# Will this change to a Trainium2 kernel pass its check?

The kernel runs 3 model parts in a row (pythia1b, helium, granmoe) on the 8 cores of one Trainium2 chip. It is written with Tile and Bass and kept as a source tree under src/, which a build step joins into one file. The check builds it, runs it in the instruction-level simulator with the race detector on, and compares the outputs with a reference. The source before the change passes.

## The change

~~~diff
--- a/src/common/exchange.py
+++ b/src/common/exchange.py
@@ -62,4 +62,20 @@
     return name, [(_slot(k.a[rows]), k.a[piece][:, n, :])], after
 def _slot(rows):
     return lambda rank: rows[:, rank * OWN : (rank + 1) * OWN]
+def beacon(k, name, order, *after):
+    sems = [k.tc.alloc_semaphore(f"beacon_{name}_{r}") for r in range(CORES)]
+    for arm in k.pool.switch_core_id(n=NODE_CORES):
+        rank = arm.logical % CORES
+        root = PhysicalAddress.from_phys(logical_to_physical_core_id(arm.logical - rank))
+        mask = get_dma_mask_from_physical(arm.pa.phys, root.phys)
+        mask &= -mask
+        for mark in after:
+            k.pool.wait_ge(mark.sem, mark.value)
+        k.pool.remote_sem_update(sems[rank], k.beacon_sent, root.pnc, root.rid, mask)
+        if rank:
+            for r in range(CORES):
+                k.pool.sem_inc(sems[r], 1)
+    for r in order:
+        k.pool.wait_ge(sems[r], 1)
+        k.pool.nop()
 
--- a/src/schedule.py
+++ b/src/schedule.py
@@ -44,6 +44,8 @@
     k.stream.feed(g_load.projections(k) + g_load.past(k, "k_past", "k_past"))
     prompt.front(k)
     prompt.projections(k)
+    k.beacon_sent = k.tc.alloc_semaphore("beacon_sent")
+    exchange.beacon(k, "m1", (4, 0, 1, 5, 2, 6, 3, 7), k.k_filled)
     up = h_load.up_low(k) + h_load.up_high(k)
     k.stream.feed(h_load.gate(k) + up[:1], k.k_filled)
     prompt.attention_and_up(k)
@@ -52,8 +54,10 @@
     second.up_first_half(k, second.EARLY)
     prompt.down_second_half(k)
     exchange.scatter_parts(k, "part_b", "send_b", "recv_b", *k.parts_b)
+    exchange.beacon(k, "m2", (4, 0, 1, 5, 2, 6, 3, 7))
     second.turn_keys(k)
     exchange.signal(k, "turned", k.keys_read)
+    exchange.beacon(k, "arrb", (4, 0, 1, 5, 2, 6, 3, 7), exchange.arrival(k, "part_b"))
     k.stream.feed(up[1:2], arrival(k, "part_b"), exchange.sent(k, "part_b"))
     prepare.repeat_keys(k)
     k.folded_b = finish.fold(k, 1, "b", 4)
@@ -61,12 +65,14 @@
     second.up_first_half(k, second.LATE)
     k.stream.feed(up[2:] + h_load.down(k), arrival(k, "y"), exchange.sent(k, "y"), k.up_done)
     second.down_first_half(k)
+    exchange.beacon(k, "arry", (4, 0, 1, 5, 2, 6, 3, 7), exchange.arrival(k, "y"))
     exchange.scatter_parts(k, "part_a", "send_a", "recv_a", *k.parts_a)
     k.stream.feed(g_load.past(k, "v_past", "v_stage") + g_load.output(k), arrival(k, "part_a"), exchange.sent(k, "part_a"))
 def layer_two(k):
     h_body.gate_and_up(k)
     exchange.to_root(k, [exchange.rows_job(k, "rows_b", "piece_b", "rows_b", k.piece_b[1], arrival(k, "part_a"))])
     exchange.signal(k, "gated", k.gate_up_done)
+    exchange.beacon(k, "gated2", (4, 0, 1, 5, 2, 6, 3, 7))
     h_body.down_first(k)
     exchange.gather(k, "x", k.a["send_x"], k.a["recv_x"], k.shared, k.parts_cleared)
     h_body.down_lane(k, 0)
@@ -77,6 +83,7 @@
     exchange.scatter_lane(k, "part_h1", "send_h", 1, "recv_h1", *k.parts_h)
     k.piece_a = rows_from_tiles(k, "own_a", "piece_a", 3, "act", k.folded_a)
     exchange.to_root(k, [exchange.rows_job(k, "rows_a", "piece_a", "rows_a", k.piece_a[1])])
+    exchange.beacon(k, "arrx", (4, 0, 1, 5, 2, 6, 3, 7), arrival(k, "x"))
 def layer_three(k):
     g_body.decode(k)
     z = ("z", [(lambda rank: k.a["recv_z"][:, rank, :], k.a["g_part"])], (k.part_z,))
~~~

## Review

The diff adds a function beacon to src/common/exchange.py, which sends remote_sem_update to a root core and then waits on one semaphore per rank. This look reads the whole of src/common/exchange.py, which the first hunk names: how do the existing functions there send, mask, wait and clear, and which names does the file import?

~~~text
$ cat -n src/common/exchange.py | sed -n '1,66p'
1	from concourse.libnrt import PhysicalAddress
2	from concourse.replica_groups import get_dma_mask_from_physical, logical_to_physical_core_id
3	from src.common.order import Mark
4	from src.common.shapes import CORES, OWN
5	NODE_CORES, ALL_ENGINES = 128, 16
6	class Port:
7	    def __init__(self, k, name):
8	        self.arrived, self.sent = (k.tc.alloc_semaphore(f"{kind}_{name}") for kind in ("arrived", "sent"))
9	        self.total, self.own = 0, k.pool.remote_dma_broadcast_local_sem_inc
10	def _open(k, name, after):
11	    port = k.ports[name] = Port(k, name)
12	    k.hold(k.pool, *after)
13	    return port
14	def _send(k, name, out, in_, after, **pattern):
15	    port = _open(k, name, after)
16	    inst = k.pool.remote_dma_broadcast_einops(out, in_, port.arrived, port.sent, **pattern)
17	    port.total = inst.ins.remote_sem_inc()
18	def to_root(k, jobs):
19	    ports = [Port(k, name) for name, _, _ in jobs]
20	    for arm in k.pool.switch_core_id(n=NODE_CORES):
21	        rank = arm.logical % CORES
22	        root = PhysicalAddress.from_phys(logical_to_physical_core_id(arm.logical - rank))
23	        mask = get_dma_mask_from_physical(arm.pa.phys, root.phys)
24	        for port, (_, transfers, after) in zip(ports, jobs):
25	            for mark in after:
26	                k.pool.wait_ge(mark.sem, mark.value)
27	            for to, source in transfers:
28	                k.pool.remote_dma(to(rank), source, port.arrived, port.sent, root.pnc, root.rid, mask)
29	            if rank:
30	                k.pool.sem_inc(port.arrived, sum(_engines(r) for r in range(CORES)) * len(transfers))
31	            if _engines(rank) < ALL_ENGINES:
32	                k.pool.sem_inc(port.sent, (ALL_ENGINES - _engines(rank)) * len(transfers))
33	        assert mask.bit_count() == _engines(rank)
34	    for port, (name, transfers, _) in zip(ports, jobs):
35	        port.total, port.own = sum(_engines(r) for r in range(CORES)) * len(transfers), ALL_ENGINES * len(transfers)
36	        k.ports[name] = port
37	def all_sent(k):
38	    for name in k.ports:
39	        k.hold(k.pool, sent(k, name))
40	def _engines(rank):
41	    return ALL_ENGINES if rank < CORES // 2 else 8
42	def arrival(k, name):
43	    return Mark(k.ports[name].arrived, k.ports[name].total, None)
44	def sent(k, name):
45	    return Mark(k.ports[name].sent, k.ports[name].own, None)
46	def signal(k, name, *after):
47	    port = _open(k, name, after)
48	    inst = k.pool.remote_sem_update_broadcast(port.arrived, port.sent)
49	    port.total = inst.ins.remote_sem_inc()
50	def flat(ap):
51	    return ap.rearrange("p a b -> p (a b)")
52	def scatter_parts(k, name, send, recv, *after):
53	    _send(k, name, k.a[recv], flat(k.a[send]), after, rearrange="R p (S f) -> S p R f")
54	def scatter_lane(k, name, send, lane, recv, *after):
55	    tiles = k.a[send].rearrange("p (i j) t -> p j i t", j=2)[:, lane]
56	    _send(k, name, k.a[recv], tiles, after, rearrange="R p S t -> S p R t")
57	def gather(k, name, mine, every, *after):
58	    _send(k, name, every, mine, after, repeat="R p f -> S p R f")
59	def rows_job(k, name, piece, rows, *after):
60	    return name, [(_slot(k.a[rows][:, n]), k.a[piece][:, n, :]) for n in range(2)], after
61	def half_rows_job(k, name, piece, n, rows, *after):
62	    return name, [(_slot(k.a[rows]), k.a[piece][:, n, :])], after
63	def _slot(rows):
64	    return lambda rank: rows[:, rank * OWN : (rank + 1) * OWN]
~~~

exchange.py showed to_root as the model for beacon: it also waits inside each arm, sends to the root and lets non-root ranks increment arrived themselves; _open calls k.hold for its marks, and Mark is imported from src/common/order.py. No clear appears in the file. This look follows that import: what are Mark and hold, and how does a Mark become a wait on an engine?

~~~text
$ cat -n src/common/order.py | sed -n '1,70p'
1	from typing import NamedTuple
2	ENGINES = ("pe", "act", "dve", "pool", "sp")
3	class Mark(NamedTuple):
4	    sem: object
5	    value: int
6	    section: str | None
7	class Count:
8	    def __init__(self, k, name, step=1):
9	        self.k, self.sem, self.step, self.value = k, k.tc.alloc_semaphore(name), step, 0
10	    def mark(self, inst):
11	        inst.then_inc(self.sem, self.step)
12	        self.value += self.step
13	        return self.now()
14	    def now(self):
15	        return Mark(self.sem, self.value, self.k.section.name)
16	class Bank:
17	    def __init__(self, number):
18	        self.number, self.free = number, ()
19	class Section:
20	    def __init__(self, k, name, ends):
21	        self.k, self.name, self.ends, self.finished = k, name, ends, {}
22	    def finish(self, names, *marks):
23	        for name in names.split():
24	            self.finished[name] = marks
25	    def __enter__(self):
26	        k = self.k
27	        assert k.section is None
28	        k.section, k.seen = self, {}
29	        for count in k.all_counts():
30	            count.value = 0
31	        for bank in k.banks:
32	            bank.free = ()
33	        k.a.touched.clear()
34	        k.loaded.clear()
35	        self.done = {}
36	        k.tc.no_sync_barrier()
37	        self.critical = k.tc.tile_critical(name=self.name, done=self.done)
38	        self.critical.__enter__()
39	        return self
40	    def __exit__(self, kind, value, trace):
41	        k = self.k
42	        if kind is None:
43	            self.list_done()
44	        k.section = None
45	        stop = self.critical.__exit__(kind, value, trace)
46	        if kind is None:
47	            k.tc.no_sync_barrier()
48	        return stop
49	    def list_done(self):
50	        k = self.k
51	        ends = [k.counts[name].now() for name in self.ends if k.counts[name].value]
52	        lists = {(m.sem, m.value): [] for marks in self.finished.values() for m in marks}
53	        free = {f"bank{b.number}": b.free for b in k.banks}
54	        for name in sorted(k.a.touched):
55	            marks = self.finished.get(name) or free.get(name) or ends
56	            for mark in marks:
57	                assert mark.section == self.name, f"{name}: finished at a mark of section {mark.section}"
58	                lists.setdefault((mark.sem, mark.value), []).append(k.a.whole(name))
59	        for c in k.all_counts():
60	            if c.value:
61	                lists.setdefault((c.sem, c.value), [])
62	        self.done.update(lists)
63	def hold(k, engine, marks):
64	    for mark in marks:
65	        if mark is None:
66	            continue
67	        assert mark.section in (None, k.section.name), f"a mark of section {mark.section} is waited for in {k.section.name}"
68	        key = (id(engine), id(mark.sem))
69	        if k.seen.get(key, 0) < mark.value:
70	            engine.wait_ge(mark.sem, mark.value)
~~~

order.py showed that a Mark names a semaphore, a value and a section; Section.__enter__ resets every count to 0, and hold refuses a mark of another section, a check that beacon skips by calling wait_ge itself. This look follows the second diff file, src/schedule.py: where do the sections begin and end around the six beacons, and where is k_filled set?

~~~text
$ cat -n src/schedule.py | sed -n '1,80p'
1	from src.common import consts, exchange, store, vectors
2	from src.common.exchange import arrival
3	from src.common.fold import rows_from_tiles
4	from src.granmoe import body as g_body
5	from src.granmoe import finish as g_finish
6	from src.granmoe import load as g_load
7	from src.granmoe import prepare, project
8	from src.helium import body as h_body
9	from src.helium import load as h_load
10	from src.pythia1b import finish, load, prompt, second
11	def run(k):
12	    with k.open("constants", ends=("pool",)):
13	        consts.emit(k)
14	        prepare.constants(k)
15	    with k.open("stack") as section:
16	        layer_one(k)
17	        layer_two(k)
18	        layer_three(k)
19	        section.finish("w_o w_down", k.down_a_done)
20	        section.finish("x w_v w_q w_k h_a h_m", k.up_done)
21	        section.finish("w_gate", k.gate_up_done)
22	        store.rows_landed(k, section, "rows_b", "rows_b", exchange.sent(k, "part_h1"))
23	        section.finish("rows_a", k.piece_a[1])
24	    store.prompt_rows(k, 1, "rows_b")
25	    with k.open("rows") as section:
26	        store.rows_landed(k, section, "rows_a", "rows_a")
27	    store.prompt_rows(k, 0, "rows_a")
28	    with k.open("final"):
29	        g_finish.fold(k, 1)
30	        exchange.all_sent(k)
31	    store.decoded(k)
32	    for n in range(2):
33	        with k.open(f"last{n}") as section:
34	            store.rows_landed(k, section, f"rows_h{n}", f"rows_h{n}")
35	        store.helium_rows(k, n)
36	def layer_one(k):
37	    for sp_half, act_half in zip(load.prompt(k, 0), load.prompt(k, 1)):
38	        k.stream.load(k.sp, *sp_half)
39	        k.stream.load(k.act, *act_half)
40	    vectors.load_gains(k)
41	    vectors.load_small(k)
42	    k.stream.feed(load.projections(k) + load.up(k) + load.out(k))
43	    vectors.load_rest(k)
44	    k.stream.feed(g_load.projections(k) + g_load.past(k, "k_past", "k_past"))
45	    prompt.front(k)
46	    prompt.projections(k)
47	    up = h_load.up_low(k) + h_load.up_high(k)
48	    k.stream.feed(h_load.gate(k) + up[:1], k.k_filled)
49	    prompt.attention_and_up(k)
50	    k.hold(k.pool, k.softmax_done)
51	    project.clear(k)
52	    second.up_first_half(k, second.EARLY)
53	    prompt.down_second_half(k)
54	    exchange.scatter_parts(k, "part_b", "send_b", "recv_b", *k.parts_b)
55	    second.turn_keys(k)
56	    exchange.signal(k, "turned", k.keys_read)
57	    k.stream.feed(up[1:2], arrival(k, "part_b"), exchange.sent(k, "part_b"))
58	    prepare.repeat_keys(k)
59	    k.folded_b = finish.fold(k, 1, "b", 4)
60	    exchange.gather(k, "y", exchange.flat(k.a["own_b"]), k.a["recv_y"], k.folded_b, arrival(k, "turned"))
61	    second.up_first_half(k, second.LATE)
62	    k.stream.feed(up[2:] + h_load.down(k), arrival(k, "y"), exchange.sent(k, "y"), k.up_done)
63	    second.down_first_half(k)
64	    exchange.scatter_parts(k, "part_a", "send_a", "recv_a", *k.parts_a)
65	    k.stream.feed(g_load.past(k, "v_past", "v_stage") + g_load.output(k), arrival(k, "part_a"), exchange.sent(k, "part_a"))
66	def layer_two(k):
67	    h_body.gate_and_up(k)
68	    exchange.to_root(k, [exchange.rows_job(k, "rows_b", "piece_b", "rows_b", k.piece_b[1], arrival(k, "part_a"))])
69	    exchange.signal(k, "gated", k.gate_up_done)
70	    h_body.down_first(k)
71	    exchange.gather(k, "x", k.a["send_x"], k.a["recv_x"], k.shared, k.parts_cleared)
72	    h_body.down_lane(k, 0)
73	    exchange.scatter_lane(k, "part_h0", "send_h", 0, "recv_h0", *k.parts_h, arrival(k, "gated"))
74	    k.values_made = [prepare.sort_values(k, engine, lane) for engine, lane in (("dve", 0), ("dve", 1), ("act", 2))]
75	    h_body.down_lane(k, 1)
76	    k.values_made.append(prepare.sort_values(k, "act", 3))
77	    exchange.scatter_lane(k, "part_h1", "send_h", 1, "recv_h1", *k.parts_h)
78	    k.piece_a = rows_from_tiles(k, "own_a", "piece_a", 3, "act", k.folded_a)
79	    exchange.to_root(k, [exchange.rows_job(k, "rows_a", "piece_a", "rows_a", k.piece_a[1])])
80	def layer_three(k):
~~~

schedule.py showed that all beacons lie in section "stack", that a wait on every port's sent semaphore follows at line 30 over k.ports, and that beacon_sent is no port; it did not show where k_filled is set. Two risks open: beacon_sent is never waited for, and 49 semaphores are added. This look follows remote_sem_update and alloc_semaphore from the diff: where does the library define them?

~~~text
$ grep -rnE 'def (remote_sem_update|alloc_semaphore|_alloc_semaphore|free_semaphore|sem_inc|sem_clear|clear_semaphores|remote_dma|remote_dma_broadcast_local_sem_inc|remote_sem_inc|switch_core_id|get_dma_mask_from_physical|no_sync_barrier|tile_critical)\b' lib/concourse
(library or docs, not printed)
~~~

The library defines remote_sem_update at lib/concourse/tile.py line 1217 and remote_dma at 1108, with core stubs at bass_core_rust.pyi 242 and 255, and alloc_semaphore at tile_rust.pyi 734. This look follows the first of them: what does the Tile method remote_sem_update require of its arguments, what does it increment locally and remotely, and does it register the outstanding local semaphore?

~~~text
$ cat -n lib/concourse/tile.py | sed -n '1195,1265p'
(library or docs, not printed)
~~~

That method belongs to a collective object that forwards to nc.gpsimd.remote_sem_update; these lines do not settle what becomes of a local semaphore that is left unwaited. This look follows to bass_core_rust.pyi line 255, which the grep named: what positional arguments, completion rule and end-of-program demands does the engine's remote_sem_update state?

~~~text
$ cat -n lib/concourse/bass_core_rust.pyi | sed -n '238,317p'
(library or docs, not printed)
~~~

The stub shows that remote_sem_update takes a semaphore for the peer, one for the sender, pid, routing id and mask, plus an optional allocation-barrier wait that beacon does not give; end-of-program demands were not stated. This look follows k_filled, alloc_semaphore and that barrier over all of src/: where is k_filled marked, who allocates or clears semaphores, and does any handshake precede the first send?

~~~text
$ grep -rnE 'k_filled|keys_read|parts_b\b|alloc_semaphore|sem_clear|barrier|handshake|all_sent|sem_inc|remote_|switch_core_id|clear_sem|k\.ports' src
src/schedule.py:30:        exchange.all_sent(k)
src/schedule.py:48:    k.stream.feed(h_load.gate(k) + up[:1], k.k_filled)
src/schedule.py:54:    exchange.scatter_parts(k, "part_b", "send_b", "recv_b", *k.parts_b)
src/schedule.py:56:    exchange.signal(k, "turned", k.keys_read)
src/common/order.py:9:        self.k, self.sem, self.step, self.value = k, k.tc.alloc_semaphore(name), step, 0
src/common/order.py:36:        k.tc.no_sync_barrier()
src/common/order.py:47:            k.tc.no_sync_barrier()
src/common/exchange.py:8:        self.arrived, self.sent = (k.tc.alloc_semaphore(f"{kind}_{name}") for kind in ("arrived", "sent"))
src/common/exchange.py:9:        self.total, self.own = 0, k.pool.remote_dma_broadcast_local_sem_inc
src/common/exchange.py:11:    port = k.ports[name] = Port(k, name)
src/common/exchange.py:16:    inst = k.pool.remote_dma_broadcast_einops(out, in_, port.arrived, port.sent, **pattern)
src/common/exchange.py:17:    port.total = inst.ins.remote_sem_inc()
src/common/exchange.py:20:    for arm in k.pool.switch_core_id(n=NODE_CORES):
src/common/exchange.py:28:                k.pool.remote_dma(to(rank), source, port.arrived, port.sent, root.pnc, root.rid, mask)
src/common/exchange.py:30:                k.pool.sem_inc(port.arrived, sum(_engines(r) for r in range(CORES)) * len(transfers))
src/common/exchange.py:32:                k.pool.sem_inc(port.sent, (ALL_ENGINES - _engines(rank)) * len(transfers))
src/common/exchange.py:36:        k.ports[name] = port
src/common/exchange.py:37:def all_sent(k):
src/common/exchange.py:38:    for name in k.ports:
src/common/exchange.py:43:    return Mark(k.ports[name].arrived, k.ports[name].total, None)
src/common/exchange.py:45:    return Mark(k.ports[name].sent, k.ports[name].own, None)
src/common/exchange.py:48:    inst = k.pool.remote_sem_update_broadcast(port.arrived, port.sent)
src/common/exchange.py:49:    port.total = inst.ins.remote_sem_inc()
src/pythia1b/project.py:27:    k.hold(k.dve, k.k_filled, k.biases_made)
src/pythia1b/prompt.py:32:    k.k_filled = k.done("pe", last)
src/pythia1b/prompt.py:69:    k.parts_b = (k.now("act"), k.now("dve"))
src/granmoe/prepare.py:25:    k.keys_read = k.done("pe", last)
src/granmoe/prepare.py:26:    return k.keys_read
~~~

k_filled is marked at prompt.py line 32 on pe; neither sem_clear nor handshake is named in src, and all_sent in exchange.py (lines 37-39) waits only for entries of k.ports. So beacon_sent lacks a wait in these lines. This look follows that semaphore into the docs: what do they say of a sender's semaphore left unwaited at the program's end, of semaphore limits, or of races in semaphore increments?

~~~text
$ grep -rnE '[Ss]emaphore.*(race|end of|clear|reset|limit|256|reuse|unwaited|never waited|in flight|exit)|local_sem|remote_sem_update|(program|kernel) (ends?|may end)|still in flight' docs
(library or docs, not printed)
~~~

The docs gave 256 semaphores per core at 00-overview.md line 102 and rules on sections in 02-tile.md; no listed line decided what happens to a sender's semaphore that is still due at the program's end. beacon_sent stays open. This look searches the library: which file checks remote increments that can land after the program ends or are unordered with it?

~~~text
$ grep -rnE '([Pp]rogram|[Kk]ernel|core).{0,30}(ends?|ended|finish(es|ed)|exits?|halts?)\b.{0,80}(semaphore|local_sem|send|increment|signal|transfer|consum)|(semaphore|local_sem|increment|signal|transfer|send)s?\b.{0,60}(before|after|at|outlive|until).{0,25}((program|kernel)('"'"'s)? (may |can )?(end|exit|finish|halt))' lib/concourse
(library or docs, not printed)
~~~

Nothing was shown about which file checks increments that land after the end, so beacon_sent, which exchange.py line 38 leaves out of its waits, is still open. This look searches the library's texts: which messages or comments treat a semaphore increment that is late, unconsumed or unordered with the program's end?

~~~text
$ grep -rnE '(end of the (program|kernel)|(program|kernel|core)('"'"'s)? (may |can |could )?ends?\b|end before|before it ends|after it ends|never waited|no wait|not waited|in flight at|kernel end|EndOf|Unwaited|UnfinishedDma)' lib/concourse
(library or docs, not printed)
~~~

The search named a check of a program's end at bass_interp.py line 5480, and at open_sends.py line 654 a text about a sender's own count that lacks a wait by GpSimd on some path. This look follows the first: what condition raises, and would the unwaited beacon_sent meet it?

~~~text
$ cat -n lib/concourse/bass_interp.py | sed -n '5474,5545p'
(library or docs, not printed)
~~~

By bass_interp.py lines 5479-5492, it is an error at the program's end if none of a core's engines waited for a semaphore increment that came from a handshake, from a DMA or from a different core; this is checked once a deadlock is ruled out, if a race detector is present and check_outstanding_dma is set; beacon_sent has no wait in the diff or in all_sent. This look follows open_sends.py line 654 from the earlier list: would the build refuse such an unwaited sender's semaphore before the simulator runs?

~~~text
$ cat -n lib/concourse/open_sends.py | sed -n '600,672p'
(library or docs, not printed)
~~~

open_sends.py lines 649 to 661 showed a refusal text for a reset of the descriptor rings while a send that counts on its own local_sem may still read them, where GpSimd does not wait for that count on every path; they did not show whether it reaches this kernel. The old code sends signal "gated" at schedule.py line 69 after the to_root of line 68, which weighs against that refusal without closing it. Remaining question: does the check fail on the unwaited beacon_sent?

## Verdict

1. Six beacons in section "stack" send a remote_sem_update to the root. Each names k.beacon_sent as the sender's semaphore and then waits on eight semaphores.
2. Arrivals: each semaphore gets an update from its rank at the root, and non-root ranks increment their own eight. The waits for 1 likely match. The increment per update was not read, but this is likely closed.
3. Sender's semaphore: exchange.py lines 37-39 wait for the sent semaphore of every entry of k.ports, called at schedule.py line 30 in section "final". beacon_sent is allocated outside Port and never enters k.ports; the diff has no wait for it. Section.__exit__ (order.py lines 40-48) adds a no_sync_barrier and waits for no such semaphore.
4. bass_interp.py lines 5479-5492: with a race detector present and check_outstanding_dma set, the program's end is checked, once a deadlock is ruled out, for increments from a handshake, from a DMA or from a different core for which none of the core's engines waited. That setting was not read.
5. Deadlock: k_filled (prompt.py line 32) is marked on pe before m1, m2 and gated2 are given no mark, and arrb, arry and arrx each stand after the send whose arrival they wait for. Pool work ahead of these marks was not fully read; open, but unlikely.
6. Ring resets (open_sends.py lines 649-661) and the 49 added semaphores stay open; both weigh less.
7. Step 3 weighs most: the increments of beacon_sent are ordered with no wait, so a semaphore race is likely.

Forecast: semaphore race.

## The check

~~~text
tile_stack_pythia1b_helium_granmoe.py: 42 modules, 1474 lines
E   concourse.bass_interp.WorkerRaceCondition: Worker process crashed during simulation: 2 (exit code 1), 3 (exit code 1), 4 (exit code 1), 6 (exit code 1), 7 (exit code 1), 8 (exit code 1)
E   Worker 2 raised bass_rust.SemaphoreRace: Pool (I-13498) clears semaphore 118:beacon_sent from 6 to 0 but is not ordered after these increments of it, which may then land after it:
E     Pool (I-720) (incremented it to 1)
E     Pool (I-2574) (incremented it to 2)
E     Pool (I-3863) (incremented it to 3)
E     Pool (I-5532) (incremented it to 4)
E     Pool (I-8029) (incremented it to 5)
E     Pool (I-10113) (incremented it to 6)
E   (The other workers' errors are in this exception's `raised`, and on stderr.)
1 failed
~~~

## Finding the cause

The run raised SemaphoreRace: Pool clears semaphore 118, beacon_sent, from 6 to 0, and six increments are not ordered before it on worker 2. This look follows the message into check.log: what counts do the other workers name, does any of them name another semaphore than beacon_sent, and do the six increments stand on each?

~~~text
$ grep -rnE 'SemaphoreRace|clears semaphore|incremented it to|RaceCondition' check.log
30:bass_rust.SemaphoreRace: Pool (I-13498) clears semaphore 118:beacon_sent from 6 to 0 but is not ordered after these increments of it, which may then land after it:
50:bass_rust.SemaphoreRace: Pool (I-13498) clears semaphore 118:beacon_sent from 6 to 0 but is not ordered after these increments of it, which may then land after it:
70:bass_rust.SemaphoreRace: Pool (I-13498) clears semaphore 118:beacon_sent from 6 to 0 but is not ordered after these increments of it, which may then land after it:
90:bass_rust.SemaphoreRace: Pool (I-13498) clears semaphore 118:beacon_sent from 6 to 0 but is not ordered after these increments of it, which may then land after it:
110:bass_rust.SemaphoreRace: Pool (I-13498) clears semaphore 118:beacon_sent from 6 to 0 but is not ordered after these increments of it, which may then land after it:
130:bass_rust.SemaphoreRace: Pool (I-13498) clears semaphore 118:beacon_sent from 6 to 0 but is not ordered after these increments of it, which may then land after it:
(50 lines in all)
~~~

check.log showed six worker reports, each naming semaphore 118, beacon_sent, cleared from 6 to 0; the increments under each report are not among the printed lines, and no other semaphore appears in them. The patch counts the beacons and makes all_sent wait on Pool for that count. Is that the missing order?

The message names beacon_sent: Pool (I-13498) clears it from 6 to 0 in each of the six reports, and the report of worker 2 lists six increments that are not ordered before the clear. The change allocates it in src/schedule.py as k.beacon_sent and passes it as the sender's semaphore to remote_sem_update in beacon, in src/common/exchange.py. Six beacons, m1, m2, arrb, arry, gated2 and arrx, each add one, which gives the count of 6. The arrival semaphores are waited for inside beacon. The sender's semaphore is not: all_sent at exchange.py loops over k.ports, and beacon_sent was never put there. So each increment can land after Pool's clear. The remote_sem_update line of beacon, with no matching wait, set it off.

~~~diff
--- a/src/common/exchange.py
+++ b/src/common/exchange.py
@@ -37,6 +37,7 @@
 def all_sent(k):
     for name in k.ports:
         k.hold(k.pool, sent(k, name))
+    k.hold(k.pool, Mark(k.beacon_sent, k.beacons, None))
 def _engines(rank):
     return ALL_ENGINES if rank < CORES // 2 else 8
 def arrival(k, name):
@@ -63,6 +64,7 @@
 def _slot(rows):
     return lambda rank: rows[:, rank * OWN : (rank + 1) * OWN]
 def beacon(k, name, order, *after):
+    k.beacons += 1
     sems = [k.tc.alloc_semaphore(f"beacon_{name}_{r}") for r in range(CORES)]
     for arm in k.pool.switch_core_id(n=NODE_CORES):
         rank = arm.logical % CORES
--- a/src/schedule.py
+++ b/src/schedule.py
@@ -44,7 +44,7 @@
     k.stream.feed(g_load.projections(k) + g_load.past(k, "k_past", "k_past"))
     prompt.front(k)
     prompt.projections(k)
-    k.beacon_sent = k.tc.alloc_semaphore("beacon_sent")
+    k.beacon_sent, k.beacons = k.tc.alloc_semaphore("beacon_sent"), 0
     exchange.beacon(k, "m1", (4, 0, 1, 5, 2, 6, 3, 7), k.k_filled)
     up = h_load.up_low(k) + h_load.up_high(k)
     k.stream.feed(h_load.gate(k) + up[:1], k.k_filled)
~~~

The check likely passes: all_sent in section "final" makes Pool wait until beacon_sent reaches 6, the count that the reports show, so the clear follows all six increments. In one form, hold is called with an engine and a list of marks, and its signature on k is the remaining uncertainty.

~~~text
tile_stack_pythia1b_helium_granmoe.py: 42 modules, 1476 lines
Relative error of output 0 in the simulator: 4.123e-03
Relative error of output 1 in the simulator: 4.886e-03
Relative error of output 2 in the simulator: 4.886e-03
1 passed
~~~

The fix was run again with one part left out at a time (lines of the changed kernel):
- src/common/exchange.py:40: needed; without it: E   concourse.bass_interp.WorkerRaceCondition: Worker process crashed during simulation: 2 (exit code 1), 3 (exit code 1), 4 (exit code 1), 5 (exit code 1), 6 (exit code 1), 7 (exit code 1)
- src/common/exchange.py:66: needed; without it: E   concourse.bass_interp.WorkerRaceCondition: Worker process crashed during simulation: 2 (exit code 1), 3 (exit code 1), 4 (exit code 1), 5 (exit code 1), 6 (exit code 1), 7 (exit code 1), 8 (exit c
- src/schedule.py:47: needed; without it: E   AttributeError: 'common_kit__Kit' object has no attribute 'beacons'

## Why

In src/common/exchange.py, beacon passes k.beacon_sent to remote_sem_update as the sender's semaphore, and the change adds no wait for it: all_sent holds Pool for the sent semaphore of each entry of k.ports, and beacon_sent is no entry. The check failed with SemaphoreRace: on worker 2, Pool (I-13498) clears beacon_sent from 6 to 0 without being ordered after six increments, as many as there are beacons. The check passed once beacon counted its calls in k.beacons and all_sent held Pool for that count. With either the hold or the count left out, it ended in WorkerRaceCondition again; those two printed lines name no semaphore.

In the source before the change and in the version that passed, all_sent held Pool for each sender's semaphore in use; the change left one out, and its clear raced with its increments.

Read before the verdict: src/common/exchange.py:1-66, src/common/order.py:1-70, src/schedule.py:1-80, lib/concourse/tile.py:1195-1265, lib/concourse/bass_core_rust.pyi:238-317, lib/concourse/bass_interp.py:5474-5545, lib/concourse/open_sends.py:600-672.
